# Will this change to a Trainium2 kernel pass its check?

The kernel runs 3 model parts in a row (amd135, samvit, qwen05) on the 8 cores of one Trainium2 chip. It is written with Tile and Bass and kept as a source tree under src/, which a build step joins into one file. The check builds it, runs it in the instruction-level simulator with the race detector on, and compares the outputs with a reference. The source before the change passes.

## The change

~~~diff
--- a/src/amd135/attend.py
+++ b/src/amd135/attend.py
@@ -31,8 +31,7 @@
     todo = chunks(k)
     done = attention.finished(k, todo, [k.sb.mask_half])
     with k.tc.tile_critical(name=f"amd{layer}_attend", done=done):
-        for piece in loads:
-            stream.issue(k, piece, done)
+        stream.refill(k, loads, done)
         attention.pe(k, todo, ORDER)
         attention.act(k, todo)
         attention.dve(k, todo)
--- a/src/amd135/config.py
+++ b/src/amd135/config.py
@@ -1,8 +1,8 @@
 WIDTH = 768
 PIECES = 4
 EPS = 1e-6
-GAIN_A = (0, 12)
-GAIN_M = (6, 18)
+GAIN_A = (0, 6)
+GAIN_M = (12, 18)
 ORDER = [step for steps in (
     "s0 s1 s2 s3 s4 r0 s5 k0 k1 m0 k2 m1 k3 m2 s6 m3 s7 r1 k4 k5 s8 m4 k6 m5 k7 m6 s9 k8 m7 k9 m8 s10 k10 m9 k11 m10 s11 m11 "
     "r2 k12 k13 m12 k14 m13 k15 m14 k16 m15 k17 m16 k18 m17 k19 m18 m19",
--- a/src/amd135/feed.py
+++ b/src/amd135/feed.py
@@ -1,7 +1,7 @@
 from src.common import mlp, norm, outproj, stream
 from src.common.mlp import DOWN, EXPAND
 from src.amd135.config import EPS, GAIN_M, PIECES, WIDTH
-def pe(k, w):
+def pe(k, w, loads):
     s, sb = k.s, k.sb
     outproj.flip_full(k)
     outproj.join(k, w["o"], (0, 1, 2, 3))
@@ -12,19 +12,23 @@
         norm.flip_blocks(k, sb.xn, i, 2 + i)
     def both(n):
         for i, signal in enumerate((s.gate_done, s.up_done)):
+            stream.arrived(k, w, 4 + 3 * n + i, loads)
             mlp.expand(k, n, w[4 + 3 * n + i], EXPAND[n % 2][i], signal, n == 0 and i == 0)
+    def down(n):
+        stream.arrived(k, w, 6 + 3 * n, loads)
+        mlp.contract(k, n, w[6 + 3 * n], n == PIECES - 1)
     both(0)
     both(1)
     mlp.flip_hid(k, 0)
     both(2)
-    mlp.contract(k, 0, w[6], False)
+    down(0)
     mlp.flip_hid(k, 1)
     both(3)
     mlp.flip_hid(k, 2)
-    mlp.contract(k, 1, w[9], False)
-    mlp.contract(k, 2, w[12], False)
+    down(1)
+    down(2)
     mlp.flip_hid(k, 3)
-    mlp.contract(k, 3, w[15], True)
+    down(3)
 def act(k, st):
     nc, s, sb = k.nc, k.s, k.sb
     outproj.mix_operand(k, nc.scalar.copy, nc.scalar.wait_ge, 0)
@@ -50,11 +54,6 @@
     for i, bank in enumerate(DOWN):
         nc.vector.wait_ge(s.down_done, 2 * (PIECES - 1) + i + 1)
         outproj.residual(k, bank, i, s.summed_f, sb.xb, not last)
-def sp(k, loads, done):
-    for piece, signal, count in loads:
-        if signal is not None:
-            k.nc.sync.wait_ge(signal, count)
-        stream.issue(k, piece, done)
 def run(k, layer, w, loads, last):
     s, sb, bank = k.s, k.sb, k.whole
     st, gain = sb.stats_m, sb.gains[:, GAIN_M[layer] : GAIN_M[layer] + 6]
@@ -76,9 +75,9 @@
         (s.summed_f, 2): [sb.x[:], sb.xb[:], bank[6], bank[7]],
     }
     with k.tc.tile_critical(name=f"amd{layer}_feed", done=done):
-        pe(k, w)
+        pe(k, w, loads)
         act(k, st)
         norm.scale(k, st, WIDTH, EPS, True)
         dve(k, st, gain, last)
-        sp(k, loads, done)
+        stream.refill(k, loads, done)
 
--- a/src/amd135/heads.py
+++ b/src/amd135/heads.py
@@ -9,8 +9,7 @@
     done[(s.operand, 2)] += [sb.gains[:], sb.minus_half[:]]
     done |= {(s.squared, 1): [], (s.scaled, 1): [], (s.pool_step, 1): [], (s.flipped, 2): []}
     with k.tc.tile_critical(name=f"amd{layer}_heads", done=done):
-        for piece in loads:
-            stream.issue(k, piece, done)
+        stream.refill(k, loads, done)
         for i in range(2):
             norm.flip_blocks(k, sb.xb, i, 6 + i)
         norm.square(k, sb.x[:], sb.xn[:, 0:768], st)
--- a/src/common/arena.py
+++ b/src/common/arena.py
@@ -39,7 +39,8 @@
     "mask_half": ([128, 320], BF),
     "cos": ([128, 2, 32], BF),
     "sin": ([128, 2, 32], BF),
-    "gains_raw": ([64, 128], BF),
+    "gains_raw": ([24, 128], BF),
+    "gains_late": ([38, 128], BF),
     "gains": ([128, 64], F32),
     "rows": ([65, 2560], BF),
     "qwen_rows": ([1, 1152], BF),
--- a/src/common/consts.py
+++ b/src/common/consts.py
@@ -24,15 +24,14 @@
     nc.gpsimd.dma_start(out=sb.mask_half[:], in_=half_d[bass.ds(k.odd, 1), :, :].rearrange("o p f -> (o p) f"))
     nc.vector.memset(sb.ones[:], 1.0)
     nc.vector.memset(sb.minus_half[:], -0.5)
-def load_gains(k, vectors):
+def load_gains(k, raw, queue, vectors):
+    for src, at in vectors:
+        n = src.size() // 128
+        flat = src if len(src.shape) == 1 else src.flatten()
+        queue.dma_start(out=raw[at : at + n, :], in_=flat.rearrange("(n p) -> n p", p=128))
+def gains_to_columns(k, raw, n, first, bank):
     nc, sb = k.nc, k.sb
-    nc.vector.memset(sb.gains_raw[:], 0.0)
-    for src, at in vectors:
-        n = src.shape[0] // 128
-        nc.scalar.dma_start(out=sb.gains_raw[at : at + n, :], in_=src.rearrange("(n p) -> n p", p=128))
-def gains_to_columns(k):
-    nc, sb = k.nc, k.sb
-    ps = k.banks[5][:, 0:32].bitcast(BF)
-    nc.tensor.transpose(ps, sb.gains_raw[:], sb.ident[0:64, 0:64])
-    nc.vector.tensor_copy(sb.gains[:], ps)
+    ps = k.banks[bank][:, 0 : n // 2].bitcast(BF)
+    nc.tensor.transpose(ps, raw[0:n, :], sb.ident[0:n, 0:n])
+    nc.vector.tensor_copy(sb.gains[:, first : first + n], ps)
 
--- a/src/common/exchange.py
+++ b/src/common/exchange.py
@@ -3,9 +3,9 @@
 SLOTS = 5
 def open_exchange(k, shared, sems):
     return k.tc.collective(replica_groups=GROUP, shared_outs=[t[:] for t in shared], sems=sems)
-def open_attention(k):
+def open_attention(k, more=()):
     sb = k.sb
-    return open_exchange(k, [sb.keys, sb.queries, sb.vals, sb.mixF, sb.mixH], SLOTS)
+    return open_exchange(k, [sb.keys, sb.queries, sb.vals, sb.mixF, sb.mixH, *more], SLOTS + len(more))
 def send(cc, slot, out, src, pattern, acquire, repeat=False):
     how = {"repeat": pattern} if repeat else {"rearrange": pattern}
     inc = cc.remote_dma_broadcast_einops(out, src, remote_sem=cc.sems[slot], **how)
--- a/src/common/stream.py
+++ b/src/common/stream.py
@@ -17,14 +17,19 @@
         (lambda t: t[0:64, 0:4, :], heads[:, :, 0, :]), (lambda t: t[64:128, 0:4, :], heads[:, :, 2, :]),
         (lambda t: t[0:64, 4:6, :], heads[:, 0:4:2, 1, :]), (lambda t: t[64:128, 4:6, :], heads[:, 1:4:2, 1, :]),
     ]
-def start(k, name, pieces):
+def start(k, name, loads):
     done = {}
     with k.tc.tile_critical(name=name, done=done):
-        for piece in pieces:
-            issue(k, piece, done)
-def issue(k, piece, done):
-    sem = k.s.ring[piece.place]
-    for out, src in piece.loads:
-        k.nc.sync.dma_start(out=out, in_=src).then_inc(sem, 16)
-    done[(sem, 16 * len(piece.loads))] = [piece[:]]
+        refill(k, loads, done)
+def arrived(k, w, place, loads):
+    if any(piece is w[place] for piece, _, _ in loads):
+        k.nc.tensor.wait_ge(k.s.ring[w[place].place], 16 * len(w[place].loads))
+def refill(k, loads, done):
+    for piece, signal, count in loads:
+        if signal is not None:
+            k.nc.sync.wait_ge(signal, count)
+        sem = k.s.ring[piece.place]
+        for out, src in piece.loads:
+            k.nc.sync.dma_start(out=out, in_=src).then_inc(sem, 16)
+        done[(sem, 16 * len(piece.loads))] = [piece[:]]
 
--- a/src/samvit/attend.py
+++ b/src/samvit/attend.py
@@ -27,8 +27,7 @@
     todo = chunks(k)
     done = attention.finished(k, todo, [k.sb.pos_full, k.sb.pos_half])
     with k.tc.tile_critical(name="sam_attend", done=done):
-        for piece in loads:
-            stream.issue(k, piece, done)
+        stream.refill(k, loads, done)
         attention.pe(k, todo, ORDER)
         attention.act(k, todo)
         attention.dve(k, todo)
--- a/src/samvit/feed.py
+++ b/src/samvit/feed.py
@@ -2,7 +2,7 @@
 from src.common.kinds import ACT, BF
 from src.common.mlp import DOWN, EXPAND, FLIP
 from src.samvit.config import BIAS_M, EPS, GAIN_M, PIECES, ROW_UP, ROWS
-def pe(k, w):
+def pe(k, w, loads):
     s, sb = k.s, k.sb
     outproj.flip_full(k)
     outproj.join(k, w["o"], (0, 1, 2, 3))
@@ -12,8 +12,10 @@
         k.nc.tensor.wait_ge(s.centered, i + 1)
         norm.flip_blocks(k, sb.xn, i, 2 + i)
     def up(n):
+        stream.arrived(k, w, 4 + 2 * n, loads)
         mlp.expand(k, n, w[4 + 2 * n], EXPAND[n % 2][0], s.up_done, n == 0, ROW_UP[n])
     def down(n):
+        stream.arrived(k, w, 5 + 2 * n, loads)
         mlp.contract(k, n, w[5 + 2 * n], n == PIECES - 1, ROWS["down"])
     up(0)
     up(1)
@@ -54,7 +56,7 @@
     for i, bank in enumerate(DOWN):
         nc.vector.wait_ge(s.down_done, 2 * (PIECES - 1) + i + 1)
         outproj.residual(k, bank, i, s.summed_f, sb.xb, False)
-def run(k, w):
+def run(k, w, loads):
     s, sb, bank = k.s, k.sb, k.whole
     st = sb.stats_m
     gain, bias = (sb.gains[:, c : c + 6] for c in (GAIN_M, BIAS_M))
@@ -75,7 +77,8 @@
         (s.summed_f, 2): [sb.x[:], sb.xb[:], bank[6], bank[7]],
     }
     with k.tc.tile_critical(name="sam_feed", done=done):
-        pe(k, w)
+        stream.refill(k, loads, done)
+        pe(k, w, loads)
         act(k)
         norm.deviation_scale(k, st, EPS)
         dve(k, st, gain, bias)
--- a/src/samvit/heads.py
+++ b/src/samvit/heads.py
@@ -11,8 +11,7 @@
     done[(s.turned, 4)] += [sb.x[:]]
     done |= {(s.aggregated, 2): [], (s.squared, 1): [], (s.scaled, 1): [], (s.pool_step, 1): [], (s.centered, 2): [sb.xb[:]], (s.flipped, 2): []}
     with k.tc.tile_critical(name="sam_heads", done=done):
-        for piece in loads:
-            stream.issue(k, piece, done)
+        stream.refill(k, loads, done)
         norm.moments(k, sb.xb, st)
         norm.deviation_scale(k, st, EPS)
         norm.center(k, sb.xb, xn, st)
--- a/src/schedule.py
+++ b/src/schedule.py
@@ -18,73 +18,83 @@
 from src.qwen05 import load as qwen_load
 from src.qwen05.plan import open_plan
 IN_ORDER = {mybir.EngineType.PE, mybir.EngineType.Activation, mybir.EngineType.SP, mybir.EngineType.Pool}
-def gains(ins):
-    out = []
-    for layer in range(2):
-        out.append((ins["amd135_g_a"][layer, :], amd_config.GAIN_A[layer]))
-        out.append((ins["amd135_g_m"][layer, :], amd_config.GAIN_M[layer]))
-    for name, at in (("g_a", sam_config.GAIN_A), ("b_a", sam_config.BIAS_A), ("g_m", sam_config.GAIN_M), ("b_m", sam_config.BIAS_M)):
-        out.append((ins[f"samvit_{name}"][:], at))
-    out.append((ins["qwen05_g_a"][:], qwen.GAIN_A))
-    out.append((ins["qwen05_g_m"][:], qwen.GAIN_M))
-    return out
-def load_input(k):
+def gains_late(ins):
+    sam = [(ins[f"samvit_{n}"][:], at - 24) for n, at in (("g_a", sam_config.GAIN_A), ("b_a", sam_config.BIAS_A), ("g_m", sam_config.GAIN_M), ("b_m", sam_config.BIAS_M))]
+    return sam + [(ins["qwen05_g_a"][:], qwen.GAIN_A - 24), (ins["qwen05_g_m"][:], qwen.GAIN_M - 24)]
+def prologue(k):
     nc, sb, ins = k.nc, k.sb, k.ins
     nc.scalar.dma_start(out=sb.xb[:], in_=ins["amd135_x"][:, :])
-    consts.load_gains(k, gains(ins))
+    consts.load_gains(k, sb.gains_raw, nc.scalar, [(ins["amd135_g_a"][:, :], 0), (ins["amd135_g_m"][:, :], 12)])
     consts.load_tables(k)
     nc.scalar.dma_start(out=sb.cos[:, 0, :], in_=ins["amd135_cos"][:, :])
     nc.scalar.dma_start(out=sb.sin[:, 1, :], in_=ins["amd135_sin"][:, :])
     nc.vector.tensor_copy(sb.x[:], sb.xb[:])
-    consts.gains_to_columns(k)
+    attention.prepare(k)
+    consts.gains_to_columns(k, sb.gains_raw, 24, 0, 5)
     nc.vector.tensor_copy(sb.cos[:, 1, :], sb.cos[:, 0, :])
     nc.vector.tensor_scalar(sb.sin[:, 0, :], sb.sin[:, 1, :], -1.0, None, OP.mult)
-    attention.prepare(k)
-def store_block(k, out):
-    with exchange.open_exchange(k, [k.sb.gather], 1) as cc:
-        exchange.gather_rows(k, cc, 0, k.sb.xb[:])
+def later_tables(k):
+    consts.load_gains(k, k.sb.gains_late, k.nc.gpsimd, gains_late(k.ins))
+    sam_loads.bias_rows(k)
+    sam_loads.position_biases(k)
+    qwen_load.small_tables(k)
+def store(k, out):
     k.nc.sync.dma_start(out=out[:, :].rearrange("(r p) f -> p r f", r=8), in_=k.sb.gather[:])
-def transformer(k, heads, attend, feed):
-    with exchange.open_attention(k) as cc:
+def transformer(k, heads, attend, feed, shared=(), beside=None, between=None):
+    with exchange.open_attention(k, shared) as cc:
         heads()
         exchange.send_heads(k, cc)
+        if beside:
+            beside(cc)
         attend()
         exchange.send_full_mix(k, cc)
         exchange.send_half_mix(k, cc)
+    if between:
+        between()
     feed()
 def run(tc, ins, outs):
     nc = tc.nc
     arena = open_arena(nc)
     k = SimpleNamespace(tc=tc, nc=nc, ins=ins, outs=outs, arena=arena, sb=arena.sb, banks=arena.banks, whole=arena.whole, s=open_signals(tc))
     a0, a1, w = amd_loads.pieces(k, 0), amd_loads.pieces(k, 1), sam_loads.pieces(k)
+    s = k.s
+    def now(w, *places):
+        return [(w[p], None, 0) for p in places]
+    def heard(w, *places):
+        first, *rest = places
+        return [(w[first], s.scored, 1)] + now(w, *rest)
+    def joined(w, *places):
+        first, *rest = places
+        return [(w[first], s.joined, 2)] + now(w, *rest)
     with tc.manual_schedule(engines=IN_ORDER):
         k.pid = nc.gpsimd.partition_id()
         k.odd = k.pid % 2
-        load_input(k)
-        sam_loads.bias_rows(k)
-        sam_loads.position_biases(k)
-        qwen_load.small_tables(k)
-        s = k.s
-        mlp = list(range(4, 16))
-        def refill(n):
-            out = [(n["o"], s.joined, 2)]
-            for i in range(4):
-                out += [(n[4 + 3 * i], s.gate_done, i + 1), (n[5 + 3 * i], s.up_done, i + 1), (n[6 + 3 * i], s.down_done, 2 * i + 2)]
-            return out
-        stream.start(k, "stream", [a0[p] for p in "kqvo"])
-        transformer(k, lambda: amd_heads.run(k, 0, a0, []),
-                    lambda: amd_attend.run(k, 0, [a0[p] for p in mlp]),
-                    lambda: amd_feed.run(k, 0, a0, [(a1[p], None, 0) for p in "kqv"] + refill(a1), False))
-        transformer(k, lambda: amd_heads.run(k, 1, a1, []),
-                    lambda: amd_attend.run(k, 1, [w[p] for p in "kqv"]),
-                    lambda: amd_feed.run(k, 1, a1, refill(w), True))
-        store_block(k, outs[0])
-        transformer(k, lambda: sam_heads.run(k, w, []), lambda: sam_attend.run(k, []), lambda: sam_feed.run(k, w))
+        prologue(k)
+        stream.start(k, "stream", now(a0, *"kqvo"))
+        transformer(
+            k, lambda: amd_heads.run(k, 0, a0, []),
+            lambda: amd_attend.run(k, 0, heard(a0, *range(4, 12))),
+            lambda: amd_feed.run(k, 0, a0, joined(a0, 12, 13, 14, 15) + now(a1, *"kqvo"), False),
+            beside=lambda cc: later_tables(k), between=lambda: consts.gains_to_columns(k, k.sb.gains_late, 38, 24, 5),
+        )
+        transformer(
+            k, lambda: amd_heads.run(k, 1, a1, now(a1, 4, 5)),
+            lambda: amd_attend.run(k, 1, heard(a1, *range(6, 12))),
+            lambda: amd_feed.run(k, 1, a1, joined(a1, 12, 13, 14, 15) + now(w, *"kqvo"), True),
+        )
+        transformer(
+            k, lambda: sam_heads.run(k, w, now(w, 4, 5)),
+            lambda: sam_attend.run(k, heard(w, 6, 7, 8, 9)),
+            lambda: sam_feed.run(k, w, joined(w, *range(10, 16))),
+            shared=[k.sb.gather], beside=lambda cc: exchange.gather_rows(k, cc, exchange.SLOTS, k.sb.xb[:]), between=lambda: store(k, outs[0]),
+        )
     q = open_plan(k)
     qwen_load.weights(k, q)
     qwen.cache_transposes(k, q)
     qwen.share_input(k, q)
-    store_block(k, outs[1])
+    with exchange.open_exchange(k, [k.sb.gather], 1) as cc:
+        exchange.gather_rows(k, cc, 0, k.sb.xb[:])
+    store(k, outs[1])
     qwen.qkv(k, q)
     qwen.own_tokens(k, q)
     qwen.attention(k, q)
~~~

## Review

The change moves weight refills into other critical sections, splits the gain loads and widens the attention exchange. Before the change, stream.start and stream.issue bring in the amd135 and samvit weights. What does src/common/stream.py define as a piece, its place in the ring and its loads, and which semaphore does each use?

~~~text
$ cat -n src/common/stream.py | sed -n '1,40p'
1	from src.common.arena import ring_piece
2	UNITS = (0, 3, 6, 9) + tuple(range(12, 36, 2))
3	class Piece:
4	    def __init__(self, k, name, place, shape, loads, unit=None):
5	        self.tensor = ring_piece(k.nc, k.arena, name, UNITS[place] if unit is None else unit, shape)
6	        self.place = place
7	        self.loads = [(cut(self.tensor), src) for cut, src in loads]
8	    def __getitem__(self, index):
9	        return self.tensor[index]
10	def rows_of(src):
11	    return src.rearrange("(b p) n -> p b n", p=128)
12	def whole(t):
13	    return t[:]
14	def head_rows(src):
15	    heads = src.rearrange("(j t e) n -> e j t n", j=4, t=3)
16	    return [
17	        (lambda t: t[0:64, 0:4, :], heads[:, :, 0, :]), (lambda t: t[64:128, 0:4, :], heads[:, :, 2, :]),
18	        (lambda t: t[0:64, 4:6, :], heads[:, 0:4:2, 1, :]), (lambda t: t[64:128, 4:6, :], heads[:, 1:4:2, 1, :]),
19	    ]
20	def start(k, name, pieces):
21	    done = {}
22	    with k.tc.tile_critical(name=name, done=done):
23	        for piece in pieces:
24	            issue(k, piece, done)
25	def issue(k, piece, done):
26	    sem = k.s.ring[piece.place]
27	    for out, src in piece.loads:
28	        k.nc.sync.dma_start(out=out, in_=src).then_inc(sem, 16)
29	    done[(sem, 16 * len(piece.loads))] = [piece[:]]
~~~

stream.py lines 1 to 29 showed that each piece takes UNITS[place] in the ring unless a unit is given, and that each of its loads increments s.ring[place] by 16. The new schedule makes SP wait on s.scored at 1 in the attend sections. Which engine increments scored and with what counts in src/common/attention.py?

~~~text
$ cat -n src/common/attention.py | sed -n '1,80p'
1	from collections import namedtuple
2	from src.common.kinds import ACT, FREE, OP
3	QueryTile = namedtuple("QueryTile", "parts scores added rows")
4	KeyTile = namedtuple("KeyTile", "lhsT rhs lo hi added values")
5	Chunk = namedtuple("Chunk", "queries keys outs")
6	PAIRS, KEY_BANKS, MIX_BANKS = ((0, 1), (2, 3)), (4, 5), (6, 7)
7	PROBS = 8
8	def width(ap):
9	    return ap.size() // ap.shape[0]
10	def columns(tile):
11	    return sum(width(rhs) for _, rhs in tile.scores)
12	def score(k, tile, i):
13	    nc, s = k.nc, k.s
14	    if i >= 2:
15	        nc.tensor.wait_ge(s.maxed, i - 1)
16	    for n, rhs in tile.scores:
17	        bank = k.banks[PAIRS[i % 2][n]]
18	        more = [a for a in tile.added if a[0] == n]
19	        for lhsT, lo, hi in tile.parts:
20	            last = nc.tensor.matmul(bank[lo:hi, 0 : width(rhs)], lhsT=lhsT, rhs=rhs, start=True, stop=not more)
21	        for m, (_, c, a, b) in enumerate(more):
22	            last = nc.tensor.matmul(bank[:, c : c + width(b)], lhsT=a, rhs=b, start=False, stop=m == len(more) - 1)
23	    last.then_inc(s.scored, 1)
24	def find_max(k, tile, i):
25	    nc, sb, s = k.nc, k.sb, k.s
26	    nc.vector.wait_ge(s.scored, i + 1)
27	    scores = k.whole[PAIRS[i % 2][0]][:, 0 : columns(tile)]
28	    nc.vector.tensor_reduce(sb.negmax[:, i : i + 1], scores, FREE, OP.max, negate=True).then_inc(s.maxed, 1)
29	def maxima_to_rows(k, c, j):
30	    nc, sb, s = k.nc, k.sb, k.s
31	    if j >= 2:
32	        nc.tensor.wait_ge(s.raised, j - 1)
33	    for n in range(4):
34	        i = 4 * c + n
35	        nc.tensor.wait_ge(s.maxed, i + 1)
36	        last = nc.tensor.matmul(k.banks[KEY_BANKS[j % 2]][64:65, 128 * n : 128 * n + 128], lhsT=sb.negmax[:, i : i + 1], rhs=sb.ident, start=True, stop=True)
37	    last.then_inc(s.rowed, 1)
38	def copy_rows(k, chunk, c, j):
39	    nc, s = k.nc, k.s
40	    nc.scalar.wait_ge(s.rowed, c + 1)
41	    rows = chunk.queries[0].rows
42	    src = k.banks[KEY_BANKS[j % 2]][64:65, :]
43	    nc.scalar.copy(rows, src.rearrange("o (r f) -> o r f", r=rows.shape[1])).then_inc(s.row_copied, 1)
44	def spread(k, t, j, c):
45	    nc, s = k.nc, k.s
46	    bank = k.banks[KEY_BANKS[j % 2]]
47	    nc.tensor.wait_ge(s.row_copied, c + 1)
48	    if j >= 2:
49	        nc.tensor.wait_ge(s.raised, j - 1)
50	    last = nc.tensor.matmul(bank[:, t.lo : t.hi], lhsT=t.lhsT, rhs=t.rhs, start=True, stop=not t.added)
51	    for m, (at, a, b) in enumerate(t.added):
52	        last = nc.tensor.matmul(bank[:, at : at + width(b)], lhsT=a, rhs=b, start=False, stop=m == len(t.added) - 1)
53	    last.then_inc(s.spread, 1)
54	def raise_up(k, t, j):
55	    nc, sb, s = k.nc, k.sb, k.s
56	    nc.scalar.wait_ge(s.spread, j + 1)
57	    if j >= PROBS:
58	        nc.scalar.wait_ge(s.mixed, j - PROBS + 1)
59	    nc.scalar.activation(sb.probs[:, j % PROBS, t.lo : t.hi], k.banks[KEY_BANKS[j % 2]][:, t.lo : t.hi], ACT.Exp, scale=0.125).then_inc(s.raised, 1)
60	def mix(k, t, j, c, first):
61	    nc, sb, s = k.nc, k.sb, k.s
62	    bank = k.banks[MIX_BANKS[c % 2]]
63	    nc.tensor.wait_ge(s.raised, j + 1)
64	    if c == 2 and j == first:
65	        nc.tensor.wait_ge(s.normed, 1)
66	    for q in range(t.lo // 128, (t.hi + 127) // 128):
67	        lo = max(t.lo, 128 * q)
68	        last = nc.tensor.matmul(
69	            bank[lo - 128 * q : 128, 65 * q : 65 * q + 65], lhsT=sb.probs[:, j % PROBS, lo : 128 * q + 128], rhs=t.values,
70	            start=j == first and q == 0, stop=True, skip_group_check=True,
71	        )
72	    last.then_inc(s.mixed, 1)
73	def normalize(k, chunk, c, tiles):
74	    nc, sb, s = k.nc, k.sb, k.s
75	    sums = k.banks[MIX_BANKS[c % 2]][:, 0:260].rearrange("p (t f) -> p t f", f=65)
76	    inverse = sb.inverse[:, 4 * c : 4 * c + 4]
77	    nc.vector.wait_ge(s.mixed, tiles)
78	    nc.vector.reciprocal(inverse, sums[:, :, 64]).then_inc(s.inverted, 1)
79	    nc.vector.wait_ge(s.inverted, c + 1)
80	    for lo, hi, out in chunk.outs:
~~~

attention.py line 23 increments scored on PE per tile. Open hazards: pieces sharing units across layers, a piece listed twice in done, the gather read of xb, gains columns and late rows, the extra exchange slot. Which units do the sam pieces take?

~~~text
$ cat -n src/samvit/loads.py | sed -n '1,70p'
1	from concourse import bass
2	from src.common.kinds import OP
3	from src.common.stream import Piece, head_rows, rows_of, whole
4	from src.samvit.config import PIECES, ROW_UP, ROWS
5	def pieces(k):
6	    ins, w = k.ins, {}
7	    for i, n in enumerate("kqv"):
8	        w[n] = Piece(k, f"sam_{n}", i, [128, 6, 768], [(whole, rows_of(ins[f"samvit_w_{n}"][:, :]))])
9	    w["o"] = Piece(k, "sam_o", 3, [128, 6, 768], head_rows(ins["samvit_w_o"][:, :]))
10	    for n in range(PIECES):
11	        c = slice(512 * n, 512 * n + 512)
12	        w[4 + 2 * n] = Piece(k, f"sam_up{n}", 4 + 2 * n, [128, 6, 512], [(whole, rows_of(ins["samvit_w_up"][:, c]))])
13	        w[5 + 2 * n] = Piece(k, f"sam_down{n}", 5 + 2 * n, [128, 4, 768], [(whole, rows_of(ins["samvit_w_down"][c, :]))])
14	    return w
15	def bias_rows(k):
16	    nc, ins, rows = k.nc, k.ins, k.sb.rows
17	    for name, (p, c) in ROWS.items():
18	        nc.gpsimd.dma_start(out=rows[p : p + 1, c : c + 768], in_=ins[f"samvit_b_{name}"][:].unsqueeze(0))
19	    up = ins["samvit_b_up"][:].unsqueeze(0)
20	    for i, n in ((0, 4), (4, 2)):
21	        p, c = ROW_UP[i]
22	        nc.gpsimd.dma_start(out=rows[p : p + 1, c : c + 512 * n], in_=up[:, 512 * i : 512 * (i + n)])
23	def position_biases(k):
24	    nc, sb = k.nc, k.sb
25	    src = k.ins["samvit_pos_bias"]
26	    def window(head, first, n):
27	        at = src[head, first]
28	        return bass.AP(at.tensor, at.offset, [[1, n], [1, 256]])
29	    for block in range(2):
30	        first = 896 - 128 * block
31	        nc.gpsimd.dma_start(out=sb.pos_full[:, block, :], in_=window(bass.ds(k.odd * 2, 1), slice(first, first + 256), 128))
32	        lo = 64 * (1 - block)
33	        first = 896 + lo - 64 * block
34	        nc.gpsimd.dma_start(out=sb.pos_half[lo : lo + 64, :], in_=window(slice(1, 2), bass.ds(first - k.odd * 64, 256), 64))
35	    for t in (sb.pos_full, sb.pos_half):
36	        nc.gpsimd.tensor_scalar(t[:], t[:], 8.0, None, OP.mult)
~~~

The pieces of amd135 are made in one module that schedule.py names as amd_loads. Which units and loads per place does src/amd135/loads.py give, so that ring places and counts can be compared?

~~~text
$ cat -n src/amd135/loads.py | sed -n '1,40p'
1	from src.common.stream import Piece, head_rows, rows_of, whole
2	from src.amd135.config import PIECES
3	def pieces(k, layer):
4	    ins, w = k.ins, {}
5	    for i, n in enumerate("kqv"):
6	        w[n] = Piece(k, f"amd{layer}_{n}", i, [128, 6, 768], [(whole, rows_of(ins[f"amd135_w_{n}"][layer, :, :]))])
7	    w["o"] = Piece(k, f"amd{layer}_o", 3, [128, 6, 768], head_rows(ins["amd135_w_o"][layer, :, :]))
8	    for n in range(PIECES):
9	        c = slice(512 * n, 512 * n + 512)
10	        for i, name in enumerate(("gate", "up")):
11	            w[4 + 3 * n + i] = Piece(k, f"amd{layer}_{name}{n}", 4 + 3 * n + i, [128, 6, 512], [(whole, rows_of(ins[f"amd135_w_{name}"][layer, :, c]))])
12	        w[6 + 3 * n] = Piece(k, f"amd{layer}_down{n}", 6 + 3 * n, [128, 4, 768], [(whole, rows_of(ins["amd135_w_down"][layer, c, :]))])
13	    return w
~~~

Both loads modules keep unit None, so each piece stays in its own place. The new gather send reads sb.xb beside the sam attention, after the sam heads section. Does src/samvit/heads.py write sb.xb or only read it?

~~~text
$ cat -n src/samvit/heads.py | sed -n '1,60p'
1	from src.common import norm, qkv, stream
2	from src.samvit.config import BIAS_A, EPS, GAIN_A, ROWS
3	def run(k, w, loads):
4	    nc, sb, s = k.nc, k.sb, k.s
5	    st, xn = sb.stats_a, sb.xn[:, 0:768]
6	    gain, bias = (sb.gains[:, c : c + 6] for c in (GAIN_A, BIAS_A))
7	    done = qkv.finished(k, w, False)
8	    done[(s.projected, 6)] += [sb.ones[:], sb.rows[:]]
9	    done[(s.split, 4)] += [sb.xn[:]]
10	    done[(s.operand, 2)] += [sb.gains[:], sb.minus_half[:], st[:]]
11	    done[(s.turned, 4)] += [sb.x[:]]
12	    done |= {(s.aggregated, 2): [], (s.squared, 1): [], (s.scaled, 1): [], (s.pool_step, 1): [], (s.centered, 2): [sb.xb[:]], (s.flipped, 2): []}
13	    with k.tc.tile_critical(name="sam_heads", done=done):
14	        for piece in loads:
15	            stream.issue(k, piece, done)
16	        norm.moments(k, sb.xb, st)
17	        norm.deviation_scale(k, st, EPS)
18	        norm.center(k, sb.xb, xn, st)
19	        nc.scalar.copy(sb.x[:], sb.xb[:])
20	        for i in range(2):
21	            nc.tensor.wait_ge(s.centered, i + 1)
22	            norm.flip_blocks(k, xn, i, 6 + i)
23	        for i in range(2):
24	            norm.gain_bias_blocks(k, sb.hT, gain, bias, i, 6 + i)
25	        qkv.pe(k, w, ROWS)
26	        qkv.act(k, None)
27	        qkv.dve(k, False)
~~~

samvit/heads.py lines 16 to 19 showed xb being read and x written, no write of xb. The gains columns are renumbered in amd135 and loaded late from 24 on. Which column does each GAIN or BIAS name hold in src?

~~~text
$ grep -rnE 'GAIN_|BIAS_|gains|sb\.gather|load_gains' src
src/qwen05/config.py:11:GAIN_A, GAIN_M = 48, 55
src/qwen05/layer.py:3:from src.qwen05.config import BLOCKS, EPS, FF_BLOCKS, GAIN_A, GAIN_M, OWN, TILES, TOKENS, WIDTH
src/qwen05/layer.py:39:    flip_and_gain(k, sb.xn[0:TOKENS, :], q.t_hT[:], sb.gains[:, GAIN_A : GAIN_A + BLOCKS], BLOCKS, 3)
src/qwen05/layer.py:127:    flip_and_gain(k, q.t_all_h[:], q.t_hT[:], sb.gains[:, GAIN_M : GAIN_M + BLOCKS], BLOCKS, 3)
src/samvit/config.py:3:GAIN_A, BIAS_A, GAIN_M, BIAS_M = 24, 30, 36, 42
src/samvit/feed.py:4:from src.samvit.config import BIAS_M, EPS, GAIN_M, PIECES, ROW_UP, ROWS
src/samvit/feed.py:60:    gain, bias = (sb.gains[:, c : c + 6] for c in (GAIN_M, BIAS_M))
src/samvit/feed.py:69:        (s.operand, 2): [sb.gains[:]],
src/samvit/heads.py:2:from src.samvit.config import BIAS_A, EPS, GAIN_A, ROWS
src/samvit/heads.py:6:    gain, bias = (sb.gains[:, c : c + 6] for c in (GAIN_A, BIAS_A))
src/samvit/heads.py:10:    done[(s.operand, 2)] += [sb.gains[:], sb.minus_half[:], st[:]]
src/schedule.py:21:def gains(ins):
src/schedule.py:24:        out.append((ins["amd135_g_a"][layer, :], amd_config.GAIN_A[layer]))
src/schedule.py:25:        out.append((ins["amd135_g_m"][layer, :], amd_config.GAIN_M[layer]))
src/schedule.py:26:    for name, at in (("g_a", sam_config.GAIN_A), ("b_a", sam_config.BIAS_A), ("g_m", sam_config.GAIN_M), ("b_m", sam_config.BIAS_M)):
src/schedule.py:28:    out.append((ins["qwen05_g_a"][:], qwen.GAIN_A))
src/schedule.py:29:    out.append((ins["qwen05_g_m"][:], qwen.GAIN_M))
src/schedule.py:34:    consts.load_gains(k, gains(ins))
src/schedule.py:39:    consts.gains_to_columns(k)
src/schedule.py:44:    with exchange.open_exchange(k, [k.sb.gather], 1) as cc:
src/schedule.py:46:    k.nc.sync.dma_start(out=out[:, :].rearrange("(r p) f -> p r f", r=8), in_=k.sb.gather[:])
src/common/arena.py:42:    "gains_raw": ([64, 128], BF),
src/common/arena.py:43:    "gains": ([128, 64], F32),
src/common/consts.py:27:def load_gains(k, vectors):
src/common/consts.py:29:    nc.vector.memset(sb.gains_raw[:], 0.0)
src/common/consts.py:32:        nc.scalar.dma_start(out=sb.gains_raw[at : at + n, :], in_=src.rearrange("(n p) -> n p", p=128))
src/common/consts.py:33:def gains_to_columns(k):
src/common/consts.py:36:    nc.tensor.transpose(ps, sb.gains_raw[:], sb.ident[0:64, 0:64])
src/common/consts.py:37:    nc.vector.tensor_copy(sb.gains[:], ps)
src/common/exchange.py:24:    send(cc, slot, k.sb.gather[:], src, "R p f -> S p R f", k.sb.gather[:], repeat=True)
src/amd135/config.py:4:GAIN_A = (0, 12)
src/amd135/config.py:5:GAIN_M = (6, 18)
src/amd135/feed.py:3:from src.amd135.config import EPS, GAIN_M, PIECES, WIDTH
src/amd135/feed.py:60:    st, gain = sb.stats_m, sb.gains[:, GAIN_M[layer] : GAIN_M[layer] + 6]
src/amd135/feed.py:68:        (s.operand, 2): [sb.gains[:]],
src/amd135/heads.py:2:from src.amd135.config import EPS, GAIN_A, WIDTH
src/amd135/heads.py:5:    st, gain = sb.stats_a, sb.gains[:, GAIN_A[layer] : GAIN_A[layer] + 6]
src/amd135/heads.py:9:    done[(s.operand, 2)] += [sb.gains[:], sb.minus_half[:]]
~~~

Gain columns 24 to 61 match the late rows. Now xb is sent inside the sam exchange and rewritten by the sam feed; when a source may be overwritten after a broadcast without a local semaphore is open. Which pages of docs speak of sources, of done conditions and of critical sections?

~~~text
$ grep -rnE 'local_sem|overwrit|done=|tile_critical|source of a send|sources' docs
(library or docs, not printed)
~~~

The docs grep pointed to docs/trainium-docs/programming-models/02-tile.md lines 118 to 147. What must done list?

~~~text
$ cat -n docs/trainium-docs/programming-models/02-tile.md | sed -n '116,176p'
(library or docs, not printed)
~~~

The page answered that a tile under several keys finishes at all of them, that listed values count from the entry of the section, and that a GpSimd DMA still running at a later REBASE is left to the kernel to order. Whether a send's source may be rewritten after the exchange is still open. Which lines of tile.py speak of remote broadcasts, their sources and the ready signal?

~~~text
$ grep -rnE '[Ss]end'"'"'s source|its source|read (its|their) source|collective_fits|NUM_COLLECTIVE_SEM_LANES|ready signal.*sourc|source.*(remote|broadcast|peers)' lib/concourse/tile.py
(library or docs, not printed)
~~~

The grep pointed to tile.py line 633. What orders a send's source there?

~~~text
$ cat -n lib/concourse/tile.py | sed -n '586,665p'
(library or docs, not printed)
~~~

tile.py lines 632 to 665 answered that a send without a local slot gets a Tile completion semaphore. The joined wait of the SP refills must mean that PE has finished reading the o piece. In src/common/outproj.py, does the second joined follow each read of the o piece?

~~~text
$ cat -n src/common/outproj.py | sed -n '1,50p'
1	from src.common.kinds import BF, OP
2	def flip_full(k):
3	    nc, sb, s = k.nc, k.sb, k.s
4	    ps = k.banks[2][:, 0:256].bitcast(BF)
5	    flat = sb.mixF[:].rearrange("p r f -> p (r f)")
6	    for b in range(4):
7	        last = nc.tensor.transpose(ps[:, b * 128 : b * 128 + 128], flat[:, b * 128 : b * 128 + 128], sb.ident)
8	    last.then_inc(s.mix_flipped, 1)
9	def flip_half(k):
10	    nc, sb, s = k.nc, k.sb, k.s
11	    ps = k.banks[3][:, 0:128].bitcast(BF)
12	    for r in range(8):
13	        j, p = r // 2, r % 2
14	        rows, c = slice(64 * (j % 2), 64 * (j % 2) + 64), 128 * (j // 2) + 64 * p
15	        last = nc.tensor.transpose(ps[rows, c : c + 64], sb.mixH[:, r, :], sb.ident[0:64, 0:64])
16	    last.then_inc(s.mix_flipped, 1)
17	def mix_operand(k, copy, wait, part):
18	    sb, s = k.sb, k.s
19	    wait(s.mix_flipped, part + 1)
20	    lo, hi = ((0, 4), (4, 6))[part]
21	    ps = k.banks[2 + part][:, 0 : 64 * (hi - lo)].bitcast(BF)
22	    copy(sb.mixT[:, lo:hi, :].rearrange("p b t -> p (b t)"), ps).then_inc(s.mix_ready, 1)
23	def join(k, w, blocks, row=None):
24	    nc, sb, s = k.nc, k.sb, k.s
25	    nc.tensor.wait_ge(s.mix_ready, 1 if blocks[0] == 0 else 2)
26	    for n in range(2):
27	        c = slice(n * 384, n * 384 + 384)
28	        out = k.banks[n][:, 0:384]
29	        for b in blocks:
30	            last = nc.tensor.matmul(out, lhsT=sb.mixT[:, b, :], rhs=w[:, b, c], start=b == 0, stop=b == 5 and row is None)
31	        if blocks[-1] == 5:
32	            if row is not None:
33	                p, at = row
34	                last = nc.tensor.matmul(out, lhsT=sb.ones[p : p + 1, :], rhs=sb.rows[p : p + 1, at + c.start : at + c.stop], start=False, stop=True)
35	            last.then_inc(s.joined, 1)
36	def residual(k, bank, i, signal, narrow=None, wide=True):
37	    nc, x = k.nc, k.sb.x
38	    c = slice(384 * i, 384 * i + 384)
39	    ps = k.banks[bank][:, 0:384]
40	    if narrow is not None:
41	        last = nc.vector.tensor_tensor(narrow[:, c], ps, x[:, c], OP.add)
42	    if wide:
43	        last = nc.vector.tensor_tensor(x[:, c], ps, x[:, c], OP.add)
44	    last.then_inc(signal, 1)
~~~

Line 35 of outproj.py follows the last matmul that reads the o piece. The lane limit is open; the grep pointed to tile.py line 1495. Does it state one?

~~~text
$ cat -n lib/concourse/tile.py | sed -n '1484,1530p'
(library or docs, not printed)
~~~

The last result stated a default ring of 8 collective slots, so the six of the sam exchange fit. No named hazard of order or count was found open on the lines read; the usable SBUF end was not printed and stays open, for one further tile of 256 bytes per partition. What does the check say of the changed kernel?

## Verdict

1. The change delays weight loads, splits the gains and sends gather inside the sam exchange.
2. Ring reuse: both loads modules keep one place per piece. Places 12 to 15 (amd) and 10 to 15 (sam) now load and are read in one section; formerly Tile ordered them across sections. For these places the new arrived wait precedes expand or contract, at 16 times the loads, counted from section entry (02-tile.md line 147). Rewrites of pieces that an earlier section read get Tile's waits.
3. The o rewrite stands behind joined 2, which outproj.py line 35 raises after the last matmul reading o.
4. Blocking: scored and joined come from PE, whose first scores and o read need no load behind those SP waits; no cycle. A tile under two done keys finishes at both.
5. Gather weighs most: sam_feed rewrites xb without a new exchange between. sam heads only reads xb, and a send without local_sem gets a Tile completion semaphore (tile.py lines 632 to 636), so the rewrite waits. Six slots fit the default 8.
6. Gains: columns 0, 6, 12, 18 match the flattened rows; 38 late rows fill 24 to 61, where sam and qwen read. The gain transposes into bank 5 stand outside sections, so Tile orders them.
7. Open: the usable SBUF end was not printed; the arena grows by 256 bytes per partition, and likely fits. Outcome: passes.

Forecast: passes.

## The check

~~~text
tile_stack_amd135_samvit_qwen05.py: 27 modules, 1366 lines
Relative error of output 0 in the simulator: 6.249e-03
Relative error of output 1 in the simulator: 7.863e-03
Relative error of output 2 in the simulator: 8.676e-03
1 passed
~~~

## What the pass rests on

The check passed with errors below 1e-2, so the forecast held. The wait in arrived is meant to order the reads of weight pieces that are loaded in the same section. Where do the library lines raise RaceCondition?

~~~text
$ grep -rnE 'RaceCondition|happens.before|vector.clock' lib/concourse
(library or docs, not printed)
~~~

The same wait is to be removed alone. Which lines of src now hold arrived and the PE wait, so that one patch line can take just the order away?

~~~text
$ grep -rnE 'arrived|tensor\.wait_ge\(k\.s\.ring' src
src/samvit/feed.py:15:        stream.arrived(k, w, 4 + 2 * n, loads)
src/samvit/feed.py:18:        stream.arrived(k, w, 5 + 2 * n, loads)
src/common/stream.py:24:def arrived(k, w, place, loads):
src/common/stream.py:26:        k.nc.tensor.wait_ge(k.s.ring[w[place].place], 16 * len(w[place].loads))
src/amd135/feed.py:15:            stream.arrived(k, w, 4 + 3 * n + i, loads)
src/amd135/feed.py:18:        stream.arrived(k, w, 6 + 3 * n, loads)
~~~

The greps answered that race errors come from a Rust detector whose rule those lines did not show, and that line 26 of src/common/stream.py holds the ring wait of arrived. Does the kernel fail once that line is emptied, and with what name?

Line 26 of src/common/stream.py makes PE wait for the ring semaphore of a piece that SP loads in the same feed section. Tile leaves the order among such a section's own instructions to the kernel, so this wait orders the load before the matmuls of expand and contract. Without it PE reads places 12 to 15 of amd135, and 10 to 15 of samvit, with no order towards the loads. The detector should report a data race on such a piece, likely place 13 in the first amd feed, since PE reads it before place 12.

~~~diff
--- a/src/common/stream.py
+++ b/src/common/stream.py
@@ -23,7 +23,7 @@
         refill(k, loads, done)
 def arrived(k, w, place, loads):
     if any(piece is w[place] for piece, _, _ in loads):
-        k.nc.tensor.wait_ge(k.s.ring[w[place].place], 16 * len(w[place].loads))
+        pass
 def refill(k, loads, done):
     for piece, signal, count in loads:
         if signal is not None:
~~~

The build should pass and the run should stop with a RaceCondition between a weight load on SP and a matmul on PE in the first amd feed, likely at gate piece 3 in place 13.

~~~text
tile_stack_amd135_samvit_qwen05.py: 27 modules, 1366 lines
E   concourse.bass_interp.WorkerRaceCondition: Worker process crashed during simulation: 1 (exit code 1), 2 (exit code 1), 3 (exit code 1), 4 (exit code 1), 5 (exit code 1), 6 (exit code 1), 7 (exit code 1), 8 (exit code 1)
E   Worker 1 raised bass_rust.RaceCondition: Single-core race (core 0)
E   READ(timed_kernel/amd0_gate3_156) without proper synchronization with prior op WRITE(timed_kernel/amd0_gate3_156) that updates ring13 to 16, but this READ only waited on ring13 >= 0. The prior op is SDMA packets on HWDGE queue of SP (qSPDynamicHW) engines 0,1,2,3,4,5,6,7,8,9,10,11,12,13,14,15 (#16 on engine 0).
E   Prior Instruction I-989 :  SP DMACopy wait:S[scored]>=12 out=[dt.bfloat16@timed_kernel/amd0_gate3_156_set:[[3072, 128], [512, 6], [1, 512]]] in=[dt.bfloat16@amd135_w_gate_set+1536:[[2048, 128], [262144, 6], [1, 512]]] queue=qSPDynamicHW mode=Copy oob_is_err=True cce_op=AluOpType.bypass single_packet=False ant_dge_precooked=True  update:S[ring13]+=16 layer=timed_kernel
E   Current Instruction I-863 :  PE Matmult wait:S[hid_done]>=2 out=[dt.float32@banks23_set:[[1024, 128], [1, 512]]] in=[dt.bfloat16@timed_kernel/amd0_gate3_156_set:[[3072, 128], [1, 512]], dt.bfloat16@timed_kernel/hT2_115_set:[[768, 128], [1, 128]]] start_tensor_calc=True stop_tensor_calc=False tile_size=(128, 128) tile_position=(0, 0)  layer=timed_kernel
E   Prior WRITE AP: PhysicalAccessPattern(ap=[[3072, 128], [512, 6], [1, 512]], offset=0, dtype=dt.bfloat16, dynamic_ap_info=None, memref='timed_kernel/amd0_gate3_156', memsetref='timed_kernel/amd0_gate3_156_set', shape_register=None, bass_ap=None)
E   Current READ AP: PhysicalAccessPattern(ap=[[3072, 128], [1, 512]], offset=0, dtype=dt.bfloat16, dynamic_ap_info=None, memref='timed_kernel/amd0_gate3_156', memsetref='timed_kernel/amd0_gate3_156_set', shape_register=None, bass_ap=None)
E   Shadow view of prior WRITE:626
E   Shadow view of current READ:690
E   Prior Instruction Traceback:
E     File "test_sim_stack_amd135_samvit_qwen05.py", line 1161, in test_tile_stack_amd135_samvit_qwen05
E       _rtest()
E     File "test_sim_stack_amd135_samvit_qwen05.py", line 867, in test_tile_stack_amd135_samvit_qwen05
E       _ret = tile_stack_amd135_samvit_qwen05_kernel(tc, ins, outs)
E     File "src/main.py:16, in tile_stack_amd135_samvit_qwen05_kernel
E       schedule__run(tc, ins, outs)
E     File "src/schedule.py:74, in schedule__run
E       schedule__transformer(
E     File "src/schedule.py:54, in schedule__transformer
E       feed()
E     File "src/schedule.py:77, in <lambda>
E       lambda: amd135_feed__run(k, 0, a0, joined(a0, 12, 13, 14, 15) + now(a1, *"kqvo"), False),
E     File "src/amd135/feed.py:82, in amd135_feed__run
E       common_stream__refill(k, loads, done)
E     File "src/common/stream.py:33, in common_stream__refill
E       k.nc.sync.dma_start(out=out, in_=src).then_inc(sem, 16)
E   Current Instruction Traceback:
E     File "test_sim_stack_amd135_samvit_qwen05.py", line 1161, in test_tile_stack_amd135_samvit_qwen05
E       _rtest()
E     File "test_sim_stack_amd135_samvit_qwen05.py", line 867, in test_tile_stack_amd135_samvit_qwen05
E       _ret = tile_stack_amd135_samvit_qwen05_kernel(tc, ins, outs)
E     File "src/main.py:16, in tile_stack_amd135_samvit_qwen05_kernel
E       schedule__run(tc, ins, outs)
E     File "src/schedule.py:74, in schedule__run
E       schedule__transformer(
E     File "src/schedule.py:54, in schedule__transformer
E       feed()
E     File "src/schedule.py:77, in <lambda>
E       lambda: amd135_feed__run(k, 0, a0, joined(a0, 12, 13, 14, 15) + now(a1, *"kqvo"), False),
E     File "src/amd135/feed.py:78, in amd135_feed__run
...
E     File "src/common/mlp.py:10, in common_mlp__expand
E       last = nc.tensor.matmul(k.banks[bank], lhsT=sb.hT2[:, b, :], rhs=w[:, b, :], start=b == 0, stop=b == 5 and row is None)
E   caused by RuntimeError: in instruction I-863: OpDebugInfo(OpDebugInfoData { op_name: None, tensorizer_id: None, filename: Some("tile_stack_amd135_samvit_qwen05.py"), lineno: Some(482), bass_funcname: Some("common_mlp__expand"), kernel_name: Some("test_tile_stack_amd135_samvit_qwen05:timed_kernel"), 
E   (The other workers' errors are in this exception's `raised`, and on stderr.)
1 failed
~~~

## Why

The change loads the last MLP pieces in the feed section that reads them: places 12 to 15 in src/amd135/feed.py, 10 to 15 in src/samvit/feed.py. Each load raises s.ring[place] by 16; for these pieces, arrived in src/common/stream.py makes PE wait for that count before expand or contract. With the wait emptied for both models, the race detector raised RaceCondition on amd0_gate3: the SP write updates ring13 to 16, while the PE matmul had waited only for ring13 >= 0. The runs do not isolate the wait at the other places, the joined wait, the gather send from xb or the split gains. The kernel passed with each amd135 and samvit MLP piece loaded in an earlier section than its matmuls or, within one section, awaited by PE on its ring semaphore, and failed when that wait was removed.

Read before the verdict: src/common/stream.py:1-40, src/common/attention.py:1-80, src/samvit/loads.py:1-70, src/amd135/loads.py:1-40, src/samvit/heads.py:1-60, docs/trainium-docs/programming-models/02-tile.md:116-176, lib/concourse/tile.py:586-665, src/common/outproj.py:1-50, lib/concourse/tile.py:1484-1530.
